# Will this change to a Trainium2 kernel pass its check?

The kernel runs 3 model parts in a row (falcon3, mt5d, qwen306) on the 8 cores of one Trainium2 chip. It is written with Tile and Bass and kept as a source tree under src/, which a build step joins into one file. The check builds it, runs it in the instruction-level simulator with the race detector on, and compares the outputs with a reference. The source before the change passes.

## The change

~~~diff
--- a/src/falcon3/down.py
+++ b/src/falcon3/down.py
@@ -30,13 +30,14 @@
             mm = matmul(k, i, j)
             if j == 7:
                 move(k, i, k.bank[i], k.P.up(mm))
+def fill(k, i):
+    k.P.wait(k.f.bank_free[i % 4])
+    for j in range(8):
+        mm = matmul(k, i, j)
+    return k.P.up(mm)
 def product(k, tiles, by_dve=False):
-    p = k.f
     for i in tiles:
-        k.P.wait(p.bank_free[i % 4])
-        for j in range(8):
-            mm = matmul(k, i, j)
-        move(k, i, k.bank[i % 4], k.P.up(mm), by_dve)
+        move(k, i, k.bank[i % 4], fill(k, i), by_dve)
 def send(k):
     k.x.scatter(k.f.part_in[0][:], k.f.part[0][:], "R p S f -> S p R f")
 def send_rest(k, lo, hi):
--- a/src/mt5d/ffn.py
+++ b/src/mt5d/ffn.py
@@ -67,21 +67,21 @@
         mm = k.pe.matmul(row[:, lo:lo + n], c.ones_f[0:n, :], p.diag[0:n, t, 0:n], start=True, stop=True, skip_group_check=True)
     k.A.wait(k.P.up(mm))
     p.r_in = k.A.up(k.act.copy(p.inv[:], row[:, 0:192]))
-def unit(k, m):
-    p = k.m
-    b = k.bank[m]
+def products(k, m):
+    p, b = k.m, k.bank[m]
     k.P.wait(p.h_in)
     for i, w in enumerate((p.gate, p.up)):
         for j in range(6):
             mm = k.pe.matmul(b[:, 192 * i:192 * i + 192], w[:, j, 128 * m:128 * m + 128], p.h[:, j, :], start=i == 0 and j == 0, stop=j == 5,
                              skip_group_check=True)
-    k.V.wait(k.P.up(mm), p.r_in)
+    return k.P.up(mm)
+def rest(k, full, banks):
+    p, acts = k.m, []
     wide = p.inv[:].unsqueeze(1).to_broadcast([128, 2, 192])
-    k.A.wait(k.V.up(k.dve.tensor_tensor(p.g[m][:], b[:, 0:384].rearrange("p (i n) -> p i n", i=2), wide, ALU.mult)))
-    return k.A.up(k.act.activation(p.act[m][:], p.g[m][:, 0, :], ACT.Gelu_apprx_tanh))
-def rest(k, banks):
-    p = k.m
-    acts = [unit(k, m) for m in range(2)]
+    for m in range(2):
+        k.V.wait(full[m], p.r_in)
+        k.A.wait(k.V.up(k.dve.tensor_tensor(p.g[m][:], k.bank[m][:, 0:384].rearrange("p (i n) -> p i n", i=2), wide, ALU.mult)))
+        acts.append(k.A.up(k.act.activation(p.act[m][:], p.g[m][:, 0, :], ACT.Gelu_apprx_tanh)))
     for m in range(2):
         k.V.wait(acts[m])
         hid = k.V.up(k.dve.tensor_tensor(p.hid[:, m, :], p.act[m][:], p.g[m][:, 1, :], ALU.mult))
--- a/src/schedule.py
+++ b/src/schedule.py
@@ -112,6 +112,7 @@
         q_load.front(k, "kv")
         q_load.values(k, 0, 2)
     m_attention.send(k, 1)
+    down.send_rest(k, 0, 192)
     with Section(k):
         k.turner.run(k, 6, (4, 5, 6))
         down.product(k, (12, 13))
@@ -121,33 +122,31 @@
     m_ffn.send_next(k)
     with Section(k):
         m_ffn.stream(k, (4, 5, 6), 0, 3)
-        m_ffn.rest(k, (4, 5, 6))
-    m_ffn.send(k)
-    down.send_rest(k, 0, 160)
+        tables(k, LN_EXP)
 def qwen306(k):
     p = k.q
     with Section(k):
-        tables(k, LN_EXP)
         q_load.rest(k)
-    with Section(k):
         q_qkv.take_x(k, 4)
-        warm(k, 7, 4)
-        q_qkv.run(k, 4, 5, 6, 3)
-        warm(k, 7, 5)
+        units = [m_ffn.products(k, 0)]
+        q_qkv.run(k, 4, 5, 6, 7)
+        units.append(m_ffn.products(k, 1))
         q_attention.scores(k, 4, 5, 6)
-        warm(k, 7, 7)
+        tiles = [(i, down.fill(k, i)) for i in (14, 15)]
         q_attention.turned(k, 4, 5, 6)
         q_attention.mixed(k, 4)
-        q_ffn.parts(k, p.wo, p.mix, 2, 2, p.part[0], p.mix_in, p.w_in["wo"])
+        q_ffn.parts(k, p.wo, p.mix, 2, 7, p.part[0], p.mix_in, p.w_in["wo"])
     q_ffn.send(k, p.sum1, p.part[0])
     with Section(k):
         k.w.hold_sent(p.part[0])
         q_load.plain(k, "down", "w_down")
-        down.product(k, (14, 15))
-    down.send_rest(k, 160, 368)
-    with Section(k):
-        m_reduce.run(k, (4, 5))
-    y1_in = m_reduce.send(k)
+        tables(k, GELU)
+        m_ffn.rest(k, units, (4, 5, 6))
+        for i, full in tiles:
+            down.move(k, i, k.bank[i % 4], full)
+        tables(k, LN_EXP)
+    m_ffn.send(k)
+    down.send_rest(k, 192, 368)
     with Section(k):
         p.x_in = q_ffn.total(k, p.sum1, 5, p.x, p.x0)
         p.norm.begin(p.x[:], "qwen306_g_m", p.x_in, p.h)
@@ -161,7 +160,9 @@
         warm(k, 7, 8)
     sum2_in = k.x.to_first(p.sum2[:], lambda r: p.sum2[:, r, :], p.part[1][:])
     with Section(k):
-        reduce.rows(k, (5, 6), reduce.add_up(k, 1, 1))
+        m_reduce.run(k, (4, 5))
+        reduce.rows(k, (6, 7), reduce.add_up(k, 1, 1))
+    y1_in = m_reduce.send(k)
     y0_in = reduce.send(k)
     k.x.first_has(sum2_in, y1_in, y0_in)
     k.is_first = k.sp_rank == 0
~~~

## Review

The diff moves down.send_rest, m_ffn.rest, m_reduce.run and several bank users inside src/schedule.py. Which order of sections, sends and bank numbers does the source before the change have?

~~~text
$ cat -n src/schedule.py | sed -n '100,179p'
100	        load.down(k, 2, 4)
101	    m_attention.send(k, 0)
102	    with Section(k):
103	        k.turner.run(k, 10, (0, 1, 2, 5))
104	        down.product(k, (11,))
105	        reduce.copy(k)
106	        q_attention.zeros(k)
107	        q_qkv.gains(k)
108	    with Section(k):
109	        cross.run(k)
110	        k.w.hold(p.mix_in)
111	        q_load.front(k, "q")
112	        q_load.front(k, "kv")
113	        q_load.values(k, 0, 2)
114	    m_attention.send(k, 1)
115	    with Section(k):
116	        k.turner.run(k, 6, (4, 5, 6))
117	        down.product(k, (12, 13))
118	    with Section(k):
119	        k.w.hold(m_ffn.first(k, lambda: tables(k, GELU)))
120	        q_load.values(k, 2, 8)
121	    m_ffn.send_next(k)
122	    with Section(k):
123	        m_ffn.stream(k, (4, 5, 6), 0, 3)
124	        m_ffn.rest(k, (4, 5, 6))
125	    m_ffn.send(k)
126	    down.send_rest(k, 0, 160)
127	def qwen306(k):
128	    p = k.q
129	    with Section(k):
130	        tables(k, LN_EXP)
131	        q_load.rest(k)
132	    with Section(k):
133	        q_qkv.take_x(k, 4)
134	        warm(k, 7, 4)
135	        q_qkv.run(k, 4, 5, 6, 3)
136	        warm(k, 7, 5)
137	        q_attention.scores(k, 4, 5, 6)
138	        warm(k, 7, 7)
139	        q_attention.turned(k, 4, 5, 6)
140	        q_attention.mixed(k, 4)
141	        q_ffn.parts(k, p.wo, p.mix, 2, 2, p.part[0], p.mix_in, p.w_in["wo"])
142	    q_ffn.send(k, p.sum1, p.part[0])
143	    with Section(k):
144	        k.w.hold_sent(p.part[0])
145	        q_load.plain(k, "down", "w_down")
146	        down.product(k, (14, 15))
147	    down.send_rest(k, 160, 368)
148	    with Section(k):
149	        m_reduce.run(k, (4, 5))
150	    y1_in = m_reduce.send(k)
151	    with Section(k):
152	        p.x_in = q_ffn.total(k, p.sum1, 5, p.x, p.x0)
153	        p.norm.begin(p.x[:], "qwen306_g_m", p.x_in, p.h)
154	        warm(k, 7, 3)
155	        factor = p.norm.factors(k.bank[6])
156	        tables(k, SILU)
157	    with Section(k):
158	        hid = q_ffn.hidden(k, factor, 0)
159	    with Section(k):
160	        q_ffn.parts(k, p.down, p.hid, 3, 2, p.part[1], hid, p.w_in["down"])
161	        warm(k, 7, 8)
162	    sum2_in = k.x.to_first(p.sum2[:], lambda r: p.sum2[:, r, :], p.part[1][:])
163	    with Section(k):
164	        reduce.rows(k, (5, 6), reduce.add_up(k, 1, 1))
165	    y0_in = reduce.send(k)
166	    k.x.first_has(sum2_in, y1_in, y0_in)
167	    k.is_first = k.sp_rank == 0
168	    reduce.store(k)
169	    with Section(k):
170	        y2 = q_ffn.total(k, p.sum2, 3, p.y2T, p.x)
171	        q_ffn.rows(k, y2, (5, 6))
172	    m_reduce.store(k)
173	    q_ffn.store(k)
174	def run(tc, ins, outs):
175	    k = Kernel(tc, ins, outs)
176	    k.c = Consts(k)
177	    k.f, k.m, k.q = plan.Plan(k.arena), m_plan.Plan(k.arena), q_plan.Plan(k.arena)
178	    f, m, q = k.f, k.m, k.q
179	    m.norm = Columns(k, m_config.TILES, m_config.OWN, m_config.DIM, m.ysq, m.r)
~~~

Those lines show send_rest(0, 160) after m_ffn.send and product(14, 15) in the section before send_rest(160, 368). The diff's first hunk is in src/falcon3/down.py. Which banks, waits and destination rows do matmul, move, fill's body and send_rest use?

~~~text
$ cat -n src/falcon3/down.py | sed -n '1,60p'
1	from src.common.tokens import pairs
2	from src.falcon3.config import DOWN, MT5
3	def move(k, i, b, full, by_dve=False):
4	    p = k.f
5	    line, copy = (k.V, k.dve.tensor_copy) if i % 2 or by_dve else (k.A, k.act.copy)
6	    line.wait(full)
7	    for at, n in ((0, 24), (24, 8)) if i >= MT5 else ((0, 24),):
8	        src = b[:, 8 * at:8 * at + 8 * n].rearrange("p (s n) -> p s n", s=8)
9	        last = copy(p.part[1][:, :, 32 * (i - MT5) + at:32 * (i - MT5) + at + n] if i >= MT5 else p.part[0][:, :, 24 * i:24 * i + 24], src)
10	    p.bank_free[i % 4] = line.up(last)
11	def matmul(k, i, j):
12	    p, n = k.f, 256 if i >= MT5 else 192
13	    part = next(g for g in range(3) if i < DOWN[g + 1])
14	    k.P.wait(p.hid_in[j], p.down_in[part][j])
15	    return k.pe.matmul(k.bank[i % 4][:, 0:n], p.down[part][:, j, pairs(i - DOWN[part])], p.hid[:, j, 0:n], start=j == 0, stop=j == 7)
16	def others(k, bank):
17	    p, b = k.f, k.bank[bank]
18	    for i in range(MT5):
19	        for j in range(8):
20	            mm = k.pe.matmul(b[:, 64 * i:64 * i + 64], p.down[0][:, j, pairs(i)], p.hid[:, j, 192:256], start=i == 0 and j == 0, stop=j == 7,
21	                             skip_group_check=True)
22	    k.A.wait(k.P.up(mm))
23	    out = p.part[1][:, :, 320:368].rearrange("p s (i n) -> p s i n", i=MT5)
24	    k.A.up(k.act.copy(out, b[:, 0:384].rearrange("p (i s n) -> p s i n", i=MT5, s=8)))
25	def first(k):
26	    p = k.f
27	    k.P.wait(*(p.bank_free[i] for i in range(4)))
28	    for j in range(8):
29	        for i in range(4):
30	            mm = matmul(k, i, j)
31	            if j == 7:
32	                move(k, i, k.bank[i], k.P.up(mm))
33	def product(k, tiles, by_dve=False):
34	    p = k.f
35	    for i in tiles:
36	        k.P.wait(p.bank_free[i % 4])
37	        for j in range(8):
38	            mm = matmul(k, i, j)
39	        move(k, i, k.bank[i % 4], k.P.up(mm), by_dve)
40	def send(k):
41	    k.x.scatter(k.f.part_in[0][:], k.f.part[0][:], "R p S f -> S p R f")
42	def send_rest(k, lo, hi):
43	    k.x.scatter(k.f.part_in[1][:, :, lo:hi], k.f.part[1][:, :, lo:hi], "R p S f -> S p R f")
~~~

The lines show that tiles 14 and 15 fill banks 2 and 3 after a bank_free wait and that move copies into part[1] columns by 32*(i-MT5). From the diff's second file, how does unit in src/mt5d/ffn.py wait, and which banks does it read?

~~~text
$ cat -n src/mt5d/ffn.py | sed -n '1,80p'
1	from src.common import norms
2	from src.common.kernel import ACT, ALU
3	from src.common.tokens import pairs
4	from src.mt5d import out
5	from src.mt5d.config import DIM, HALVES
6	def gain(k, n):
7	    return k.c.col("mt5d_g_m").unsqueeze(3).to_broadcast([128, 3, 2, n])
8	def first(k, behind):
9	    p, c = k.m, k.c
10	    b, u, o = k.bank[1], k.bank[2], k.bank[7]
11	    split = "p (r m) n -> p r m n"
12	    k.P.wait(*p.w_in["wco"])
13	    full = k.P.up(out.product(k, out.side_by_side(b, 16), p.wco, p.mix_all[1], range(6), 0, 16))
14	    k.V.wait(full)
15	    x_in = k.V.up(k.dve.tensor_tensor(p.l_x[:], b[:, 0:96].rearrange("p (i n) -> p i n", i=6), p.x[:, :, 0:16], ALU.add))
16	    k.A.wait(x_in)
17	    sq = k.A.up(k.act.activation(p.l_sq[:], p.l_x[:], ACT.Square))
18	    k.V.wait(x_in)
19	    h = k.V.up(k.dve.tensor_tensor(p.l_h[:].rearrange(split, m=2), p.l_x[:].rearrange(split, m=2), gain(k, 16), ALU.mult))
20	    k.P.wait(sq)
21	    for i in range(6):
22	        mm = k.pe.matmul(k.bank[0][:, 0:16], c.ones[:], p.l_sq[:, i, :], start=i == 0, stop=i == 5)
23	    ready = norms.rsqrt(k, p.l_r[:], k.bank[0][:, 0:16], DIM, k.P.up(mm))
24	    behind()
25	    k.P.wait(h, *p.w_in["gate"], *p.w_in["up"])
26	    for n, w in enumerate(t[:, :, 128 * m:128 * m + 128] for t in (p.gate, p.up) for m in range(2)):
27	        for j in range(6):
28	            mm = k.pe.matmul(u[:, 16 * n:16 * n + 16], w[:, j, :], p.l_h[:, j, :], start=n == 0 and j == 0, stop=j == 5, skip_group_check=True)
29	    k.V.wait(k.P.up(mm), ready)
30	    four = "p (i n) -> p i n"
31	    r = p.l_r[:].unsqueeze(1).to_broadcast([128, 4, 16])
32	    k.A.wait(k.V.up(k.dve.tensor_tensor(p.l_g[:].rearrange(four, i=4), u[:, 0:64].rearrange(four, i=4), r, ALU.mult)))
33	    k.V.wait(k.A.up(k.act.activation(p.l_act[:], p.l_g[:, 0:32], ACT.Gelu_apprx_tanh)))
34	    hid = k.V.up(k.dve.tensor_tensor(p.l_hid[:].rearrange("p m n -> p (m n)"), p.l_act[:], p.l_g[:, 32:64], ALU.mult))
35	    k.P.wait(hid, *p.w_in["down"])
36	    for j in range(2):
37	        for i in range(6):
38	            mm = k.pe.matmul(o[:, 16 * i:16 * i + 16], p.down[:, j, pairs(i)], p.l_hid[:, j, :], start=i == 0 and j == 0, stop=j == 1,
39	                             skip_group_check=True)
40	    k.V.wait(k.P.up(mm))
41	    return k.V.up(k.dve.scalar_tensor_tensor(p.next[:], p.l_x[:], c.core[:], o[:, 0:96].rearrange("p (i n) -> p i n", i=6), ALU.mult, ALU.add))
42	def stream(k, banks, column, row):
43	    p, c, sq = k.m, k.c, []
44	    for u, bank in enumerate(banks):
45	        b, at = k.bank[bank], slice(2 * u, 2 * u + 2)
46	        k.V.wait(k.P.up(out.product(k, out.side_by_side(b, 192, 2 * u), p.wco, p.mix_all[1], (2 * u, 2 * u + 1), 0, 192)))
47	        x_in = k.V.up(k.dve.tensor_tensor(p.x[:, at, :], b[:, 0:384].rearrange("p (i n) -> p i n", i=2), p.x[:, at, :], ALU.add))
48	        k.A.wait(x_in)
49	        for m in range(2):
50	            h_in = k.act.activation(p.h[:, 2 * u + m, :], p.x[:, 2 * u + m, :], ACT.Copy, scale=c.col("mt5d_g_m")[:, u, m:m + 1])
51	        p.h_in = k.A.up(h_in)
52	        k.G.wait(x_in)
53	        sq.append(k.G.up(k.pool.tensor_tensor(p.sq[:, at, :], p.x[:, at, :], p.x[:, at, :], ALU.mult)))
54	    col, row = k.bank[column], k.bank[row]
55	    k.P.wait(*sq)
56	    for t, (lo, n) in enumerate(HALVES):
57	        for j in range(6):
58	            mm = k.pe.matmul(col[0:n, t:t + 1], p.sq[:, j, lo:lo + n], c.ones[:, 0:1], start=t == 0 and j == 0, stop=j == 5, skip_group_check=True)
59	    full = k.P.up(mm)
60	    r = [p.small[0:n, 17 + t:18 + t] for t, (_, n) in enumerate(HALVES)]
61	    ready = [norms.power(k, r[t], col[0:n, t:t + 1], DIM, full)[1] for t, (_, n) in enumerate(HALVES)]
62	    for t, (lo, n) in enumerate(HALVES):
63	        k.V.wait(ready[t])
64	        diag = k.V.up(k.dve.tensor_scalar(p.diag[0:n, t, 0:n], c.ident_f[0:n, 0:n], r[t], None, ALU.mult))
65	    k.P.wait(diag)
66	    for t, (lo, n) in enumerate(HALVES):
67	        mm = k.pe.matmul(row[:, lo:lo + n], c.ones_f[0:n, :], p.diag[0:n, t, 0:n], start=True, stop=True, skip_group_check=True)
68	    k.A.wait(k.P.up(mm))
69	    p.r_in = k.A.up(k.act.copy(p.inv[:], row[:, 0:192]))
70	def unit(k, m):
71	    p = k.m
72	    b = k.bank[m]
73	    k.P.wait(p.h_in)
74	    for i, w in enumerate((p.gate, p.up)):
75	        for j in range(6):
76	            mm = k.pe.matmul(b[:, 192 * i:192 * i + 192], w[:, j, 128 * m:128 * m + 128], p.h[:, j, :], start=i == 0 and j == 0, stop=j == 5,
77	                             skip_group_check=True)
78	    k.V.wait(k.P.up(mm), p.r_in)
79	    wide = p.inv[:].unsqueeze(1).to_broadcast([128, 2, 192])
80	    k.A.wait(k.V.up(k.dve.tensor_tensor(p.g[m][:], b[:, 0:384].rearrange("p (i n) -> p i n", i=2), wide, ALU.mult)))
~~~

The lines show products reading weights gate and up and h, and stream leaving bank 3 as row, copied on ACT to p.inv. Hazard candidates: banks 0 to 3 held across sections, gate, up, part and x memory, counts. Where are Section, warm and the line helpers defined, and which uses of banks exist?

~~~text
$ grep -rnE 'class |def (warm|tables|wait|up|hold|hold_sent|scatter|gather)\b|bank\[|k\.bank\b' src
src/schedule.py:11:def tables(k, name):
src/schedule.py:38:        k.c.turn_cols(k, k.bank[6])
src/schedule.py:87:        k.w.hold(p.norm.factors(k.bank[5]))
src/schedule.py:155:        factor = p.norm.factors(k.bank[6])
src/qwen306/plan.py:3:class Plan:
src/qwen306/attention.py:12:    b, n = k.bank[C], k.bank[A]
src/qwen306/attention.py:30:    t = k.bank[B].bitcast(BF16)
src/qwen306/attention.py:40:    s = k.bank[C]
src/qwen306/attention.py:46:    o = k.bank[A]
src/qwen306/ffn.py:5:    b = k.bank[bank]
src/qwen306/ffn.py:13:    b = k.bank[bank]
src/qwen306/ffn.py:18:    b = k.bank[bank]
src/qwen306/ffn.py:32:        b = k.bank[banks[h]].bitcast(BF16)
src/qwen306/cache.py:2:class Turner:
src/qwen306/cache.py:10:            ps = k.bank[bank].bitcast(BF16)
src/qwen306/qkv.py:7:    b = k.bank[A]
src/qwen306/qkv.py:21:    b, v = k.bank[B], k.bank[C]
src/qwen306/qkv.py:24:    mark = p.norm.sums(k.bank[A], column=True)
src/qwen306/qkv.py:35:    s_in = k.V.up(k.dve.tensor_scalar(p.r[:], k.bank[A][:, 0:16], scale / DIM, scale * EPS, ALU.mult, ALU.add))
src/qwen306/qkv.py:37:    k.A.wait(k.A.up(k.act.activation(p.col[:], k.bank[A][0:16, 64:65], ACT.Ln, bias=c.eps[0:16, :], scale=1.0 / DIM)))
src/qwen306/qkv.py:39:    n, r = k.bank[A], k.bank[D]
src/common/products.py:7:            mm = k.pe.matmul(bank[:, at + tokens * i:at + tokens * i + tokens], w[:, j, how(i)], src[:, j, :],
src/common/warm.py:1:def warm(k, bank, count):
src/common/warm.py:4:        mm = k.pe.matmul(k.bank[bank][:], k.c.zero[:, 0:128], k.c.zero[:], start=True, stop=True)
src/common/arena.py:11:class Arena:
src/common/arena.py:35:class Region:
src/common/lines.py:1:class Counter:
src/common/lines.py:5:    def up(self, ins, by=1, line=None):
src/common/lines.py:13:class Line(Counter):
src/common/lines.py:17:    def up(self, ins):
src/common/lines.py:23:    def wait(self, *marks):
src/common/lines.py:32:class Engine:
src/common/lines.py:44:class Section:
src/common/stream.py:3:class Stream:
src/common/stream.py:19:    def hold(self, *marks):
src/common/stream.py:21:    def hold_sent(self, tensor):
src/common/stream.py:25:class Batch:
src/common/consts.py:14:class Consts:
src/common/exchange.py:10:class Exchange:
src/common/exchange.py:25:    def gather(self, dst, src, pattern, late=False):
(118 lines in all)
~~~

The diff keeps mt5d's gate, up, h, inv and down weights alive longer, through the qwen306 loads. In which arena placements do these tiles lie?

~~~text
$ grep -rnE 'place|\.at\(|arena|over|until|tile\(' src/mt5d/plan.py
1:from src.common.arena import BF16, F32
~~~

The two greps gave Section in src/common/lines.py, no answer on placement (the plan shows an import), and banks taken by parameter in qwen306. What do Section, wait and up order?

~~~text
$ cat -n src/common/lines.py | sed -n '1,75p'
1	class Counter:
2	    def __init__(self, k, name):
3	        self.k, self.sem, self.n, self.base, self.clocks = k, k.tc.alloc_semaphore(name), 0, 0, {}
4	        k.counters.append(self)
5	    def up(self, ins, by=1, line=None):
6	        ins.then_inc(self.sem, by)
7	        self.n += by
8	        self.clocks[self.n] = dict(line.seen)
9	        return self, self.n
10	def implies(mark, other):
11	    (who, n), (c, m) = mark, other
12	    return n >= m if who is c else who.clocks[n].get(c, 0) >= m
13	class Line(Counter):
14	    def __init__(self, k, eng, name):
15	        super().__init__(k, name)
16	        self.eng, self.seen, self.name, self.open = eng, {}, name, set()
17	    def up(self, ins):
18	        mark = super().up(ins, 1, self)
19	        for touched in self.open:
20	            self.k.section.touch(mark, *touched)
21	        self.open = set()
22	        return mark
23	    def wait(self, *marks):
24	        for m in marks:
25	            if m is None:
26	                continue
27	            who, n = m
28	            if n > who.base and n > self.seen.get(who, 0):
29	                self.eng.wait_ge(who.sem, n - who.base)
30	                for c, v in (*who.clocks[n].items(), (who, n)):
31	                    self.seen[c] = max(v, self.seen.get(c, 0))
32	class Engine:
33	    def __init__(self, line):
34	        self.line = line
35	    def __getattr__(self, name):
36	        method, line = getattr(self.line.eng, name), self.line
37	        def call(*args, **kw):
38	            named = (("out" if i == 0 else "", a) for i, a in enumerate(args))
39	            for key, a in (*named, *kw.items()):
40	                if hasattr(a, "tensor"):
41	                    line.open.add((a.tensor.name, key in ("out", "accum_out")))
42	            return method(*args, **kw)
43	        return call
44	class Section:
45	    def __init__(self, k):
46	        self.k, self.done, self.last = k, {}, {}
47	    def __enter__(self):
48	        for c in self.k.counters:
49	            c.base = c.n
50	        self.body = self.k.tc.tile_critical(done=self.done)
51	        self.body.__enter__()
52	        self.k.section = self
53	        return self
54	    def touch(self, mark, name, writes):
55	        who, n = mark
56	        self.last.setdefault((name, writes), {})[who] = n
57	    def marks(self, name):
58	        found = dict(self.last.get((name, True), {}))
59	        if not (found and name in self.k.arena.constants):
60	            for who, n in self.last.get((name, False), {}).items():
61	                found[who] = max(n, found.get(who, 0))
62	        found = list(found.items())
63	        return [m for m in found if not any(implies(o, m) for o in found if o is not m)]
64	    def __exit__(self, *exc):
65	        if exc[0] is None:
66	            for c in self.k.counters:
67	                if c.n > c.base:
68	                    self.done[c.sem, c.n - c.base] = []
69	                assert not getattr(c, "open", None), f"{c.name}: no mark behind the uses of {c.open}"
70	            for name in dict.fromkeys(name for name, _ in self.last):
71	                for who, n in self.marks(name):
72	                    self.done.setdefault((who.sem, n - who.base), []).append(self.k.arena.tensors[name][:])
73	        self.k.section = None
74	        return self.body.__exit__(*exc)
~~~

lines.py shows each Section as a tile_critical body whose counters restart from base; marks from an earlier section are skipped by wait, and tensors touched are passed in done. That leaves memory: qwen306 loads start before m_ffn.rest now. Where does src/mt5d/plan.py, whose import line was listed, place gate, up, down, h, inv and part?

~~~text
$ cat -n src/mt5d/plan.py | sed -n '1,60p'
1	from src.common.arena import BF16, F32
2	from src.common.stages import F_DOWN, F_DOWN2, F_FFN, F_FFN2, F_FRONT, F_WO2, M_CO, M_CROSS, M_FFN, M_MID, M_OUT, M_QKV, M_SELF, Q_ATT, Q_FFN, Q_OUT, Q_QKV
3	class Plan:
4	    def __init__(self, a):
5	        self.w_in = {}
6	        C = a.region("C", 16)
7	        self.mem = C.take("m_mem", [128, 5, 768], BF16, (F_FRONT, F_WO2))
8	        self.memT = C.take("m_memT", [128, 6, 640], BF16, (F_FRONT, F_WO2))
9	        A = a.region("A", 0, 24)
10	        self.wo = A.take("m_wo", [128, 6, 768], BF16, (F_FFN, M_CROSS))
11	        self.wco = A.take("m_wco", [128, 6, 768], BF16, (M_QKV, M_FFN))
12	        self.x = A.take("m_x", [128, 6, 192], F32, (M_MID, Q_FFN))
13	        self.sq = a.region("A", 45.75).take("m_sq", [128, 6, 192], BF16, (M_MID, M_FFN))
14	        self.h = a.region("E", 8).take("m_h", [128, 6, 192], BF16, (M_MID, Q_FFN))
15	        D = a.region("D")
16	        for n in ("wck", "wcv", "wq", "wk", "wv", "wcq"):
17	            setattr(self, n, D.take("m_" + n, [128, 6, 128], BF16, (F_FRONT, M_CROSS)))
18	        self.ck = D.take("m_ck", [128, 640], BF16, (F_FRONT, M_CROSS))
19	        self.cv = D.take("m_cv", [128, 5, 128], BF16, (F_FRONT, M_CROSS))
20	        B = a.region("B0")
21	        self.gate = B.take("m_gate", [128, 6, 256], BF16, (F_FFN2, Q_FFN))
22	        self.up = B.take("m_up", [128, 6, 256], BF16, (F_FFN2, Q_FFN))
23	        self.down = B.take("m_down", [128, 2, 768], BF16, (F_FFN2, Q_FFN))
24	        self.y0_all = B.take("m_y0_all", [128, 8, 144], BF16, (M_QKV, M_CROSS))
25	        self.r_all = B.take("m_r_all", [128, 8, 24], F32, (M_QKV, M_FFN))
26	        self.mix_all = [t.take(f"m_mix_all{i}", [128, 8, 192], BF16, (M_SELF, M_FFN)) for i, t in enumerate((B, D))]
27	        self.part_in = B.take("m_part_in", [128, 8, 144], BF16, (M_FFN, Q_OUT))
28	        self.next_in = B.take("m_next_in", [128, 8, 96], BF16, (M_FFN, Q_QKV))
29	        self.part = B.take("m_part", [128, 8, 6, 24], BF16, (M_SELF, Q_OUT))
30	        self.next = B.take("m_next", [128, 6, 16], BF16, (M_FFN, Q_ATT))
31	        self.hid = B.take("m_hid", [128, 2, 192], BF16, (M_FFN, Q_FFN))
32	        self.l_x = B.take("m_l_x", [128, 6, 16], F32, (M_FFN, M_FFN))
33	        self.l_sq, self.l_h = (B.take("m_l_" + n, [128, 6, 16], BF16, (M_FFN, M_FFN)) for n in ("sq", "h"))
34	        self.l_r, self.l_g = (B.take("m_l_" + n, [128, w], F32, (M_FFN, M_FFN)) for n, w in (("r", 16), ("g", 64)))
35	        self.l_act = B.take("m_l_act", [128, 32], F32, (M_FFN, M_FFN))
36	        self.l_hid = B.take("m_l_hid", [128, 2, 16], BF16, (M_FFN, M_FFN))
37	        self.g = [B.take(f"m_g{i}", [128, 2, 192], F32, (M_FFN, Q_FFN)) for i in range(2)]
38	        self.act = [B.take(f"m_act{i}", [128, 192], F32, (M_FFN, Q_FFN)) for i in range(2)]
39	        S = a.region("S", 4, 4)
40	        live = (F_DOWN2, Q_FFN)
41	        self.y0 = S.take("m_y0", [128, 6, 24], BF16, live)
42	        self.ysq = S.take("m_ysq", [128, 6, 24], BF16, live)
43	        self.r = S.take("m_r", [128, 24], F32, live)
44	        self.small = S.take("m_small", [128, 24], F32, live)
45	        self.qk = S.take("m_qk", [128, 2, 192], BF16, live)
46	        self.mix = S.take("m_mix", [128, 192], BF16, live)
47	        self.inv = S.take("m_inv", [128, 192], F32, live)
48	        self.memT_in, self.cv_in = [], []
49	        S = a.region("S", 13, 8)
50	        self.vT = S.take("m_vT", [128, 192], BF16, (M_QKV, M_SELF))
51	        self.v = S.take("m_v", [128, 2, 128], BF16, (M_QKV, M_SELF))
52	        self.p = [S.take(f"m_p{g}", [128, n], BF16, (M_SELF, M_SELF)) for g, n in enumerate((128, 128, 192))]
53	        self.pT = [S.take(f"m_pT{g}", [128, n, 128], BF16, (M_SELF, M_SELF)) for g, n in enumerate((1, 1, 2))]
54	        S = a.region("S", 13, 8)
55	        self.cp = [S.take(f"m_cp{g}", [128, 640], BF16, (M_CROSS, M_CROSS)) for g in range(3)]
56	        self.cpT = [S.take(f"m_cpT{g}", [128, 5, 128], BF16, (M_CROSS, M_CROSS)) for g in range(3)]
57	        S = a.region("S", 16, 5)
58	        self.diag = S.take("m_diag", [128, 2, 128], F32, (M_FFN, M_OUT))
59	        self.y1T = S.take("m_y1T", [128, 6, 24], BF16, (M_OUT, Q_OUT))
60	        self.y1r = S.take("m_y1r", [24, 768], BF16, (M_OUT, Q_OUT))
~~~

mt5d/plan.py keeps gate, up, down, h, inv, g, act, hid to Q_FFN, but next_in only to Q_QKV and diag to M_OUT, while part_in reaches Q_OUT. The diff moves m_reduce.run later, after q_ffn.parts for down. Which tiles does src/mt5d/reduce.py, named by m_reduce, read, and with which waits?

~~~text
$ cat -n src/mt5d/reduce.py | sed -n '1,50p'
1	from src.common.arena import BF16
2	from src.common.products import added
3	def run(k, banks):
4	    p, c = k.m, k.c
5	    b = k.bank[banks[0]]
6	    k.V.wait(added(k, b[:, 0:144], lambda s: p.part_in[:, s, :]))
7	    total = k.V.up(k.dve.tensor_copy(p.y1T[:], b[:, 0:144].rearrange("p (i n) -> p i n", i=6)))
8	    b = k.bank[banks[1]].bitcast(BF16)
9	    k.P.wait(total)
10	    for i in range(6):
11	        full = k.pe.transpose(b[0:24, 128 * i:128 * i + 128], p.y1T[:, i, :], c.ident[:])
12	    k.A.wait(k.P.up(full))
13	    src = b[0:24, 0:768].rearrange("p (c m n) -> p c m n", c=3, m=2)
14	    k.A.up(k.act.copy(p.y1r[:].rearrange("p (c n m) -> p c m n", c=3, m=2), src))
15	def send(k):
16	    return k.x.to_first(k.y1_all[:, :], lambda r: k.y1_all[24 * r:24 * r + 24, :], k.m.y1r[:])
17	def store(k):
18	    k.sp.dma_start(out=k.outs[1][:, :], in_=k.y1_all[:, :], cond=k.is_first)
~~~

mt5d/reduce.py does not read next_in: it sums part_in in bank 4 and transposes in bank 5, both with waits on the sum and copy; ACT writes y1r. The same section now calls reduce.rows(6, 7) and add_up(1, 1), named in the diff. Which banks, tiles and scratch do they share in src/falcon3/reduce.py?

~~~text
$ cat -n src/falcon3/reduce.py | sed -n '1,50p'
1	from src.common.arena import BF16
2	from src.common.products import added
3	from src.falcon3.config import MT5, OUT
4	def add_up(k, i, bank):
5	    p, b = k.f, k.bank[bank]
6	    x1 = p.x1_own[:].rearrange("p r (m n) -> p (r m) n", m=2)
7	    if i == 0:
8	        k.V.wait(added(k, b[:, 0:144], lambda s: p.part_in[0][:, s, :], x1[:, 0:MT5, 0:24]))
9	        return k.V.up(k.dve.tensor_copy(k.m.y0[:], b[:, 0:144].rearrange("p (i n) -> p i n", n=24)))
10	    added(k, b[:, 0:320], lambda s: p.part_in[1][:, s, 0:320], x1[:, MT5:OUT, :])
11	    k.V.wait(added(k, b[:, 320:368], lambda s: p.part_in[1][:, s, 320:368], x1[:, 0:MT5, 24:32], first=False))
12	    k.dve.tensor_copy(p.y0T[:, MT5:OUT, :], b[:, 0:320].rearrange("p (i n) -> p i n", n=32))
13	    return k.V.up(k.dve.tensor_copy(p.y0T[:, 0:MT5, 24:32], b[:, 320:368].rearrange("p (i n) -> p i n", n=8)))
14	def copy(k):
15	    k.G.up(k.pool.tensor_copy(k.f.y0T[:, 0:MT5, 0:24], k.m.y0[:]))
16	def rows(k, banks, after):
17	    p, c = k.f, k.c
18	    k.P.wait(after)
19	    for h in range(2):
20	        b = k.bank[banks[h]].bitcast(BF16)
21	        for j in range(8):
22	            full = k.pe.transpose(b[0:32, 128 * j:128 * j + 128], p.y0T[:, 8 * h + j, :], c.ident[:])
23	        src = b[0:32, 0:1024].rearrange("p (c m n) -> p c m n", c=4, m=2)
24	        dst = p.y0r[:, 1024 * h:1024 * h + 1024].rearrange("p (c n m) -> p c m n", c=4, m=2)
25	        line, copy = (k.A, k.act.copy) if h else (k.V, k.dve.tensor_copy)
26	        line.wait(k.P.up(full))
27	        line.up(copy(dst, src))
28	def send(k):
29	    return k.x.to_first(k.y0_all[:, :], lambda r: k.y0_all[32 * r:32 * r + 32, :], k.f.y0r[:])
30	def store(k):
31	    by_token = lambda rows: rows.rearrange("(r j) d -> j r d", r=8)
32	    got = by_token(k.y0_all[:, :])
33	    for lo, hi, rows in ((0, 24, slice(0, 192)), (24, 32, slice(192, 256))):
34	        out = by_token(k.outs[0][rows, :])
35	        for d in range(0, 2048, 1024):
36	            k.sp.dma_start(out=out[:, :, d:d + 1024], in_=got[lo:hi, :, d:d + 1024], cond=k.is_first)
~~~

In reduce.py add_up uses bank 1 and rows uses banks 6 and 7, apart from banks 4 and 5 and from y1T and y1r, so the merged section shares no bank. The diff reorders scatter and to_first calls. How does src/common/exchange.py, listed earlier, assign their semaphores and counts?

~~~text
$ cat -n src/common/exchange.py | sed -n '1,80p'
1	from concourse import mybir
2	from concourse.libnrt import ArmIdentity, get_dma_mask_from_physical
3	ARMS = 128
4	def core_of(arm, rank):
5	    first = int(arm) - int(arm) % 8
6	    chip = [ArmIdentity(first + q, n=ARMS) for q in range(8)]
7	    return next(a.pa for a in chip if a.logical % 8 == rank)
8	def route(arm, source, target):
9	    return get_dma_mask_from_physical(core_of(arm, source).phys, core_of(arm, target).phys)
10	class Exchange:
11	    def __init__(self, k, sems, shared):
12	        self.tc = k.tc
13	        self.block = k.tc.collective(replica_groups=[list(range(8))], sems=sems, shared_outs=shared)
14	        self.cc = self.block.__enter__()
15	        self.free = list(self.cc.sems)
16	    def send(self, dst, src, late, **pattern):
17	        sem = self.free.pop(0)
18	        arrival = sem, self.cc.remote_dma_broadcast_einops(dst, src, remote_sem=sem, **pattern), dst
19	        if late:
20	            return arrival
21	        self.arrive(arrival)
22	    def arrive(self, arrival, block=False):
23	        sem, inc, dst = arrival
24	        self.cc.wait_inc(sem, inc, acquire=[dst], block_collective=block)
25	    def gather(self, dst, src, pattern, late=False):
26	        return self.send(dst, src, late, repeat=pattern)
27	    def scatter(self, dst, src, pattern):
28	        self.send(dst, src, False, rearrange=pattern)
29	    def to_first(self, dst, slot, src):
30	        sem = self.free.pop(0)
31	        for arm in self.tc.SwitchCoreId([mybir.EngineType.Pool], n=ARMS):
32	            rank, target = arm.logical % 8, core_of(arm, 0)
33	            self.cc.remote_dma(slot(rank), src, remote_sem=sem, pid=target.pnc, routing_id=target.rid,
34	                               dma_engine_mask=route(arm, rank, 0))
35	        return sem, dst
36	    def first_has(self, *arrivals):
37	        for arm in self.tc.SwitchCoreId([mybir.EngineType.Pool], n=ARMS):
38	            if arm.logical % 8 == 0:
39	                for sem, dst in arrivals:
40	                    self.cc.wait_inc(sem, sum(route(arm, r, 0).bit_count() for r in range(8)), acquire=[dst])
41	    def close(self):
42	        self.block.__exit__(None, None, None)
~~~

exchange.py gives each send a fresh semaphore, so reordering sum2, y1 and y0 mixes no counts. Yet a scatter writes the destination on other cores, and columns 0 to 192 now leave before m_ffn.first. What does the falcon3 plan, imported by schedule.py as plan, put under part_in[1], part and down, and from which stage?

~~~text
$ cat -n src/falcon3/plan.py | sed -n '1,60p'
1	from src.common.arena import BF16, F32
2	from src.falcon3.config import DOWN
3	from src.common.stages import F_ATT, F_DOWN, F_FFN, F_FFN2, F_FRONT, F_WO, F_WO2, M_CO, M_FFN, M_MID, M_OUT, M_QKV, M_SELF, Q_FFN, Q_OUT
4	EARLY = (F_FRONT, F_FRONT)
5	class Plan:
6	    def __init__(self, a):
7	        self.ffn_in = {}
8	        A = a.region("A")
9	        self.x_rows = A.take("f_x_rows", [128, 2, 2048], BF16, EARLY)
10	        self.xT = A.take("f_xT", [128, 16, 256], BF16, EARLY)
11	        self.wq, self.wk, self.wv = (A.take(f"f_w{n}", [128, 16, 256], BF16, EARLY) for n in "qkv")
12	        self.wo = A.take("f_wo", [128, 16, 256], BF16, (F_FRONT, F_WO2))
13	        B = a.region("B0"), a.region("B1")
14	        self.gate, self.up = ([r.take(f"f_{n}{g}", [128, 4, 1024], BF16, (F_FRONT, F_FFN)) for g in range(4)] for r, n in zip(B, ("gate", "up")))
15	        C = a.region("C")
16	        self.down_in = [[], [], []]
17	        self.down = [C.take(f"f_down{i}", [128, 8, 128 * (DOWN[i + 1] - DOWN[i])], BF16, (F_FFN, M_CO)) for i in range(3)]
18	        self.x_gained = a.region("C").take("f_x_gained", [128, 2, 256], F32, (F_FRONT, F_WO2))
19	        E = a.region("E")
20	        self.mix_all = [E.take(f"f_mix_all{t}", [128, 8, 256], BF16, (F_ATT, F_WO2)) for t in range(2)]
21	        self.x1_all = [E.take(f"f_x1_all{t}", [128, 8, 256], BF16, (F_WO, F_FFN2)) for t in range(2)]
22	        self.x1_own = E.take("f_x1_own", [128, 8, 64], BF16, (F_WO2, Q_FFN))
23	        self.ssq_all = E.take("f_ssq_all", [8, 256], F32, (F_WO, F_FFN))
24	        self.part_in = [a.region(r, at).take(f"f_part_in{i}", [128, 8, n], BF16, live) for i, (r, at, n, live) in enumerate((
25	            ("E", 0, 144, (F_DOWN, M_QKV)), ("A", 40, 368, (M_CO, Q_FFN))))]
26	        self.part = [a.region("E", 8 + 2.25 * i).take(f"f_part{i}", [128, 8, n], BF16, (F_DOWN, last)) for i, (n, last) in enumerate((
27	            (144, M_SELF), (368, Q_FFN)))]
28	        self.junk = a.region("E", 8).take("f_junk", [128, 2048], BF16, EARLY)
29	        S = a.region("S", 0, 8)
30	        self.q, self.k, self.v = (S.take(f"f_{n}", [128, 2, 256], BF16, (F_FRONT, F_ATT)) for n in "qkv")
31	        self.mix = [S.take(f"f_mix{t}", [128, 256], BF16, (F_ATT, F_WO2)) for t in range(2)]
32	        self.x_ownT = S.take("f_x_ownT", [128, 2, 256], BF16, (F_FRONT, F_WO2))
33	        self.rbc = S.take("f_rbc", [128, 256], F32, (F_FRONT, F_FFN2))
34	        self.small = S.take("f_small", [128, 16], F32, (F_FRONT, F_FFN))
35	        F = a.region("S", 8, 9)
36	        self.t1, self.t2 = (F.take(f"f_t{i}", [128, 2, 256], F32, EARLY) for i in (1, 2))
37	        self.tables = F.take("f_tables", [128, 2, 256], F32, EARLY)
38	        self.cos_rows, self.sin_rows = (F.take(f"f_{n}_rows", [128, 2, 128], BF16, EARLY) for n in ("cos", "sin"))
39	        self.diag = F.take("f_diag", [128, 2, 128], F32, EARLY)
40	        self.gain, self.gain_raw = F.take("f_gain", [128, 16], F32, EARLY), F.take("f_gain_raw", [128, 16], BF16, EARLY)
41	        W = a.region("S", 8, 8)
42	        self.x1f = [W.take(f"f_x1f{t}", [128, 2, 128], F32, (F_WO, F_FFN)) for t in range(2)]
43	        self.x1g = [W.take(f"f_x1g{t}", [128, 256], BF16, (F_WO, F_FFN)) for t in range(2)]
44	        self.sq = [W.take(f"f_sq{t}", [128, 256], BF16, (F_WO, F_WO2)) for t in range(2)]
45	        self.x1b = W.take("f_x1b", [128, 8, 64], BF16, (F_WO, F_FFN))
46	        self.ssq = W.take("f_ssq", [1, 256], F32, (F_WO, F_FFN))
47	        self.diag2 = W.take("f_diag2", [128, 2, 128], F32, (F_WO, F_FFN))
48	        T = a.region("S", 17, 4)
49	        self.p = [T.take(f"f_p{t}", [128, 256], BF16, (F_ATT, F_ATT)) for t in range(2)]
50	        self.pT = [T.take(f"f_pT{t}", [128, 2, 128], BF16, (F_ATT, F_ATT)) for t in range(2)]
51	        self.plain = a.region("S", 20).take("f_plain", [128, 2, 256], BF16, EARLY)
52	        self.x_own = a.region("S", 19).take("f_x_own", [128, 2, 256], BF16, (F_FRONT, F_ATT))
53	        self.hid = a.region("S", 0).take("f_hid", [128, 8, 256], BF16, (F_FFN, M_CO))
54	        self.act = [a.region("S", 4 + 3 * t).take(f"f_act{t}", [128, 256], F32, (F_FFN, F_FFN2)) for t in range(2)]
55	        self.glu = [a.region("S", 16 + 2 * t).take(f"f_glu{t}", [128, 2, 256], F32, (F_FFN, F_FFN2)) for t in range(2)]
56	        Y = a.region("S", 8, 5)
57	        self.y0T = Y.take("f_y0T", [128, 16, 32], BF16, (F_DOWN, Q_OUT))
58	        self.y0r = Y.take("f_y0r", [32, 2048], BF16, (M_OUT, Q_OUT))
~~~

The falcon3 plan puts part_in[1] in A at 40 from M_CO, part[1] in E at 10.25 to Q_FFN, and down and hid only to M_CO. Whether another tile sits there stays open. Do the qwen306 plan's tiles, in the file listed earlier, overlap these or gate, up, h, inv, g, act and hid in time?

~~~text
$ cat -n src/qwen306/plan.py | sed -n '1,70p'
1	from src.common.arena import BF16, F32
2	from src.common.stages import F_FFN2, M_CO, M_FFN, M_OUT, M_SELF, Q_ATT, Q_FFN, Q_OUT, Q_QKV
3	class Plan:
4	    def __init__(self, a):
5	        self.w_in = {}
6	        B = a.region("B1")
7	        self.v_past = B.take("q_v_past", [128, 16, 4, 128], BF16, (F_FFN2 + 1, Q_ATT))
8	        self.k_rows = B.take("q_k_rows", [128, 16, 4, 128], BF16, (F_FFN2 + 1, Q_QKV))
9	        self.kT = a.region("A", 24).take("q_kT", [128, 16, 512], BF16, (M_SELF, Q_ATT))
10	        C = a.region("C")
11	        self.gate, self.up = (C.take("q_" + n, [128, 8, 384], BF16, (M_FFN, Q_FFN)) for n in ("gate", "up"))
12	        self.sum1 = a.region("X").take("q_sum1", [128, 8, 128], BF16, (M_CO, Q_OUT))
13	        self.sum2 = a.region("B0", 29.5).take("q_sum2", [128, 8, 128], BF16, (M_CO, Q_OUT))
14	        A = a.region("A")
15	        self.wq = A.take("q_wq", [128, 8, 256], BF16, (M_CO, Q_OUT))
16	        self.wk = A.take("q_wk", [128, 8, 128], BF16, (M_CO, Q_OUT))
17	        self.wv = A.take("q_wv", [128, 8, 128], BF16, (M_CO, Q_OUT))
18	        self.wo = A.take("q_wo", [128, 2, 1024], BF16, (M_OUT, Q_OUT))
19	        self.down = A.take("q_down", [128, 3, 1024], BF16, (M_OUT, Q_OUT))
20	        E = a.region("E", 0, 8)
21	        live = (M_CO, Q_OUT)
22	        self.qpad = E.take("q_qpad", [128, 16, 32], BF16, live)
23	        self.qrow = E.take("q_qrow", [128, 4, 32], BF16, live)
24	        self.x = E.take("q_x", [128, 8, 16], F32, live)
25	        self.x0 = E.take("q_x0", [128, 8, 16], BF16, live)
26	        self.h = E.take("q_h", [128, 8, 16], BF16, live)
27	        self.sq = E.take("q_sq", [128, 8, 16], BF16, live)
28	        self.r = E.take("q_r", [128, 16], F32, live)
29	        self.col = E.take("q_col", [16, 1], F32, live)
30	        self.u, self.usq, self.ur, self.t, self.gain, self.gain_cos = (
31	            E.take("q_" + n, [128, 48], F32, live) for n in ("u", "usq", "ur", "t", "gain", "gain_cos"))
32	        self.inv = E.take("q_inv", [128, 32], F32, live)
33	        self.k = E.take("q_k", [128, 16], BF16, live)
34	        self.v = E.take("q_v", [16, 128], BF16, live)
35	        self.s2 = E.take("q_s2", [128, 16], F32, live)
36	        self.small = E.take("q_small", [128, 8], F32, live)
37	        self.p = E.take("q_p", [128, 528], BF16, live)
38	        self.pT = E.take("q_pT", [128, 5, 32], BF16, live)
39	        self.mix = E.take("q_mix", [128, 2, 16], BF16, live)
40	        self.part = [E.take(f"q_part{i}", [128, 128], BF16, live) for i in range(2)]
41	        self.g = E.take("q_g", [128, 2, 48], F32, live)
42	        self.act = E.take("q_act", [128, 48], F32, live)
43	        self.hid = E.take("q_hid", [128, 3, 16], BF16, live)
44	        S = a.region("S", 13, 5)
45	        self.y2T = S.take("q_y2T", [128, 8, 16], BF16, (Q_FFN, Q_OUT))
46	        self.y2r = S.take("q_y2r", [16, 1024], BF16, (Q_FFN, Q_OUT))
~~~

The qwen306 plan showed q_wo and q_down in A below 18 and no tile over m_x, m_h or B0 below 29.5; kT ends in A at 40, where part_in[1] starts. Section entry waits and exact DMA ordering of q_load.rest were not read. Does the check on the changed kernel pass?

## Verdict

1. The change splits fill from move and products from rest, delays m_ffn.rest and m_reduce.run, and sends part[1] columns 0:192 early.
2. Banks: down.py:11-15 puts tiles 14 and 15 in banks 2 and 3; ffn.py:70-77 uses 0 and 1. The qwen306 section passes 4, 5, 6, 7; m_ffn.rest gets 4, 5, 6. Likely closed; the inner lines of q_qkv were not opened.
3. Marks crossing sections are skipped (lines.py:28), but done lists touched tensors (lines.py:70-72). How tile_critical honours it was not read; existing code likely relies on it.
4. Memory: mt5d/plan.py:12-38 keeps x, h, gate, up, down, hid, g, act to Q_FFN. q_wo and q_down end at 8+4+6=18 in A; m_x starts at 9+9=18. q_sum2 starts at 29.5 in B0.
5. Early scatter: columns 0:192 are six tiles of 32, 6 to 11, tile 11 copied at schedule.py:104. part_in[1] lies at A 40 to 45.75, after kT (24+16=40) and before m_sq; f_wo ended at F_WO2.
6. Semaphores: exchange.py:17 and 30 take a fresh one per send, so y1 after sum2 mixes nothing.
7. Merged reduce: mt5d/reduce.py:3-14 uses banks 4, 5; falcon3/reduce.py:4-27 uses 1, 6, 7, with other tiles.
8. Open: q_load.rest sharing a section with its users, weighed as low. The heaviest risk, cross-section banks, likely holds.

Forecast: passes.

## The check

~~~text
tile_stack_falcon3_mt5d_qwen306.py: 41 modules, 1856 lines
Relative error of output 0 in the simulator: 4.505e-03
Relative error of output 1 in the simulator: 7.476e-03
Relative error of output 2 in the simulator: 7.299e-03
1 passed
~~~

## What the pass rests on

The check passed with errors of 4.505e-03, 7.476e-03 and 7.299e-03. The diff also moved q_ffn.parts from bank 2 to bank 7, while fill now leaves tile 14 in bank 2. Which columns does parts in src/qwen306/ffn.py use, and which engine copies them out?

~~~text
$ cat -n src/qwen306/ffn.py | sed -n '1,30p'
1	from src.common.arena import BF16
2	from src.common.kernel import ACT, ALU
3	from src.common.products import added, columns, plain
4	def parts(k, w, src, depth, bank, out, after, loaded):
5	    b = k.bank[bank]
6	    k.P.wait(after, *loaded)
7	    k.A.wait(columns(k, b, w, src, 8, depth, 16))
8	    k.A.up(k.act.copy(out[:], b[:, 0:128]))
9	def send(k, dst, src):
10	    k.x.gather(dst[:], src[:], "R p f -> S p R f")
11	def total(k, parts_in, bank, out, x):
12	    p = k.q
13	    b = k.bank[bank]
14	    k.V.wait(added(k, b[:, 0:128], lambda s: parts_in[:, s, :]), p.x_in)
15	    return k.V.up(k.dve.tensor_tensor(out[:], b[:, 0:128].rearrange("p (i n) -> p i n", i=8), x[:], ALU.add))
16	def hidden(k, factor, bank):
17	    p = k.q
18	    b = k.bank[bank]
19	    k.P.wait(p.norm.ready, *p.w_in["gate"], *p.w_in["up"])
20	    columns(k, b, p.gate, p.h, 3, 8, 16, plain)
21	    k.V.wait(columns(k, b, p.up, p.h, 3, 8, 16, plain, at=48), factor)
22	    wide = p.r[:].unsqueeze(1).to_broadcast([128, 6, 16])
23	    scaled = k.V.up(k.dve.tensor_tensor(p.g[:].rearrange("p i (m n) -> p (i m) n", n=16), b[:, 0:96].rearrange("p (m n) -> p m n", n=16), wide, ALU.mult))
24	    k.A.wait(scaled)
25	    act = k.A.up(k.act.activation(p.act[:], p.g[:, 0, :], ACT.Silu))
26	    k.V.wait(act)
27	    return k.V.up(k.dve.tensor_tensor(p.hid[:].rearrange("p m n -> p (m n)"), p.act[:], p.g[:, 1, :], ALU.mult))
28	def rows(k, total_in, banks):
29	    p, c = k.q, k.c
30	    k.P.wait(total_in)
~~~

The patch would alter one line in the changed src/schedule.py. How does that line of q_ffn.parts stand there between the fills of tiles 14 and 15 and their moves?

~~~text
$ cat -n src/schedule.py | sed -n '122,168p'
122	    m_ffn.send_next(k)
123	    with Section(k):
124	        m_ffn.stream(k, (4, 5, 6), 0, 3)
125	        tables(k, LN_EXP)
126	def qwen306(k):
127	    p = k.q
128	    with Section(k):
129	        q_load.rest(k)
130	        q_qkv.take_x(k, 4)
131	        units = [m_ffn.products(k, 0)]
132	        q_qkv.run(k, 4, 5, 6, 7)
133	        units.append(m_ffn.products(k, 1))
134	        q_attention.scores(k, 4, 5, 6)
135	        tiles = [(i, down.fill(k, i)) for i in (14, 15)]
136	        q_attention.turned(k, 4, 5, 6)
137	        q_attention.mixed(k, 4)
138	        q_ffn.parts(k, p.wo, p.mix, 2, 7, p.part[0], p.mix_in, p.w_in["wo"])
139	    q_ffn.send(k, p.sum1, p.part[0])
140	    with Section(k):
141	        k.w.hold_sent(p.part[0])
142	        q_load.plain(k, "down", "w_down")
143	        tables(k, GELU)
144	        m_ffn.rest(k, units, (4, 5, 6))
145	        for i, full in tiles:
146	            down.move(k, i, k.bank[i % 4], full)
147	        tables(k, LN_EXP)
148	    m_ffn.send(k)
149	    down.send_rest(k, 192, 368)
150	    with Section(k):
151	        p.x_in = q_ffn.total(k, p.sum1, 5, p.x, p.x0)
152	        p.norm.begin(p.x[:], "qwen306_g_m", p.x_in, p.h)
153	        warm(k, 7, 3)
154	        factor = p.norm.factors(k.bank[6])
155	        tables(k, SILU)
156	    with Section(k):
157	        hid = q_ffn.hidden(k, factor, 0)
158	    with Section(k):
159	        q_ffn.parts(k, p.down, p.hid, 3, 2, p.part[1], hid, p.w_in["down"])
160	        warm(k, 7, 8)
161	    sum2_in = k.x.to_first(p.sum2[:], lambda r: p.sum2[:, r, :], p.part[1][:])
162	    with Section(k):
163	        m_reduce.run(k, (4, 5))
164	        reduce.rows(k, (6, 7), reduce.add_up(k, 1, 1))
165	    y1_in = m_reduce.send(k)
166	    y0_in = reduce.send(k)
167	    k.x.first_has(sum2_in, y1_in, y0_in)
168	    k.is_first = k.sp_rank == 0
~~~

q_ffn.parts writes from column 0 of its bank and ACT copies columns 0:128; in src/schedule.py it stands at line 138 between the fill at 135 and the move at 146. With bank 2 put back there, does tile 14 still reach part[1] intact?

The choice of bank 7 for q_ffn.parts at src/schedule.py line 138 guards the sums of tile 14, which down.fill leaves in bank 2 at line 135 until down.move copies them at line 146. With bank 2 the wo product overwrites its columns 0:128 on the same tensor engine, in order after fill and before move. No wait is lost, so the race detector should have nothing to report; the move copies wo sums into part[1], and output 0 should come out wrong.

~~~diff
--- a/src/schedule.py
+++ b/src/schedule.py
@@ -135,7 +135,7 @@
         tiles = [(i, down.fill(k, i)) for i in (14, 15)]
         q_attention.turned(k, 4, 5, 6)
         q_attention.mixed(k, 4)
-        q_ffn.parts(k, p.wo, p.mix, 2, 7, p.part[0], p.mix_in, p.w_in["wo"])
+        q_ffn.parts(k, p.wo, p.mix, 2, 2, p.part[0], p.mix_in, p.w_in["wo"])
     q_ffn.send(k, p.sum1, p.part[0])
     with Section(k):
         k.w.hold_sent(p.part[0])
~~~

Wrong values are likely: the build and all 8 cores should finish without a race report, and the comparison should fail on output 0, since half of tile 14's columns hold wo sums. Outputs 1 and 2 likely stay right.

~~~text
tile_stack_falcon3_mt5d_qwen306.py: 41 modules, 1856 lines
Relative error of output 0 in the simulator: 8.327e-02
Relative error of output 1 in the simulator: 7.476e-03
Relative error of output 2 in the simulator: 7.299e-03
E   AssertionError: relative error 8.327493e-02 > 2e-2 in output 0
E   assert 0.08327492633328598 < 0.02
1 failed
~~~

## Why

In src/schedule.py the changed kernel fills banks 2 and 3 with tiles 14 and 15 of src/falcon3/down.py in one Section, and down.move copies them into part[1] in the next. Between fill and move, q_ffn.parts runs on bank 7. With bank 2 there instead, the wo product took the bank that held tile 14: output 0 failed with 8.327e-02 against 2e-2, the other two errors stayed the same, and no race was reported. The runs do not isolate the other parts, such as the mt5d products in banks 0 and 1, the earlier scatter, or the ordering between Sections. In these runs, output 0 held when the wo product used a bank with no sums still to be copied, and failed when it used tile 14's.

Read before the verdict: src/schedule.py:100-179, src/falcon3/down.py:1-60, src/mt5d/ffn.py:1-80, src/common/lines.py:1-75, src/mt5d/plan.py:1-60, src/mt5d/reduce.py:1-50, src/falcon3/reduce.py:1-50, src/common/exchange.py:1-80, src/falcon3/plan.py:1-60, src/qwen306/plan.py:1-70.
